# Will this change to a Trainium2 kernel pass its check?

The kernel runs 3 model parts in a row (pythia1b, helium, granmoe) on the 8 cores of one Trainium2 chip. It is written with Tile and Bass and kept as a source tree under src/, which a build step joins into one file. The check builds it, runs it in the instruction-level simulator with the race detector on, and compares the outputs with a reference. The source before the change passes.

## The change

~~~diff
--- a/src/common/setup.py
+++ b/src/common/setup.py
@@ -1,5 +1,5 @@
 from src.common import constants
-from src.common.names import BF, F32, P
+from src.common.names import ACT, BF, F32, P
 from src.common.vectors import FIRST, SECOND, Vectors
 def place(k):
     place = k.arena.place
@@ -11,6 +11,7 @@
     k.vectors = [Vectors(k, 1024, FIRST, "a"), Vectors(k, 2304, SECOND, "b")]
 def early(k):
     nc = k.nc
+    nc.scalar.preload_act_table(ACT.Sqrt)
     constants.identity(nc, k.ident[:])
     nc.vector.memset(k.eps[:, 0:1], 1e-6)
     nc.vector.memset(k.eps[:, 1:2], 1e-5)
--- a/src/pythia1b/load.py
+++ b/src/pythia1b/load.py
@@ -4,15 +4,13 @@
 def rows(k, s):
     p, x = k.py, k.ins["pythia1b_x"]
     for i in range(3):
-        for h, queue in enumerate((k.nc.scalar, k.nc.sync)):
-            cols = slice(1024 * h, 1024 * h + 1024)
-            k.stream.load(s, p.x[i], p.x[i][:, cols], x[i * P:(i + 1) * P, cols], queue)
+        k.stream.load(s, p.x[i], p.x[i][:], x[i * P:(i + 1) * P, :], k.nc.scalar)
 def angles(k):
     names = zip(k.py.angles, ("pythia1b_cos", "pythia1b_sin"))
     return [(t, t[:, :, 32 * h:32 * h + 32], k.ins[name][:, :].rearrange("(t p) n -> p t n", p=P)) for t, name in names for h in range(2)]
 def residual(k):
-    src = k.ins["pythia1b_x"][:, bass.ds(k.nc.sync.partition_id() * 256, 256)]
-    k.nc.sync.dma_start(out=k.py.xc[:], in_=src.rearrange("(t p) n -> p t n", p=P))
+    src = k.ins["pythia1b_x"][:, bass.ds(k.nc.scalar.partition_id() * 256, 256)]
+    k.nc.scalar.dma_start(out=k.py.xc[:], in_=src.rearrange("(t p) n -> p t n", p=P))
 def weights(k):
     p = k.py
     w = lambda n: k.ins["pythia1b_" + n]
--- a/src/pythia1b/norm.py
+++ b/src/pythia1b/norm.py
@@ -27,28 +27,29 @@
     evacuate.copy(k, reader, bank, done, p.xt[:, 8 * h:8 * h + 8, i * P:(i + 1) * P], bank.b.rearrange("p (c t) -> p c t", c=8))
     s.frees(bank.free, p.xt)
     s.frees(done, p.x[i])
+def scale_on_dve(k, i, h, m):
+    nc, p = k.nc, k.py
+    half = p.x[i][:, 1024 * h:1024 * h + 1024]
+    return k.dve.up(nc.vector.tensor_scalar(out=half, in0=half, scalar1=p.mv[:, i, 0:1], scalar2=p.mv[:, i, 3:4], op0=ALU.subtract, op1=ALU.mult), after=m)
 def emit(k):
     nc, p = k.nc, k.py
     act, dve = nc.scalar, nc.vector
+    scaled = []
     with Section(k) as s:
         for c in range(4):
             chunk(k, 0, c)
-        roots = [root(k, 0)]
-        scaled = []
+        m = root(k, 0)
         for i in (1, 2):
-            for c in range(4):
+            chunk(k, i, 0)
+            scaled.append(scale_on_act(k, i - 1, factors(k, i - 1, m)))
+            for c in range(1, 4):
                 chunk(k, i, c)
-                if c == 1:
-                    scaled.append(scale_on_act(k, i - 1, factors(k, i - 1, roots[-1])))
-            roots.append(root(k, i))
-            turn(k, s, i - 1, 0, scaled[i - 1], act)
-            if i == 2:
-                m = factors(k, 2, roots[2])
-                halves = [k.dve.up(dve.tensor_scalar(out=p.x[2][:, 1024 * h:1024 * h + 1024], in0=p.x[2][:, 1024 * h:1024 * h + 1024],
-                                                     scalar1=p.mv[:, 2, 0:1], scalar2=p.mv[:, 2, 3:4], op0=ALU.subtract, op1=ALU.mult), after=m) for h in range(2)]
-            turn(k, s, i - 1, 1, scaled[i - 1], (act, dve)[i - 1])
-        turn(k, s, 2, 0, halves[0], dve)
-        turn(k, s, 2, 1, halves[1], act)
+            m = root(k, i)
+        m = factors(k, 2, m)
+        halves = [scale_on_dve(k, 2, h, m) for h in range(2)]
+        for i, marks, readers in ((0, scaled[:1] * 2, (act, act)), (1, scaled[1:] * 2, (dve, dve)), (2, halves, (dve, act))):
+            for h in range(2):
+                turn(k, s, i, h, marks[h], readers[h])
         s.frees(halves[1], p.stats, p.mv)
         s.frees(scaled[1], p.mv)
 
--- a/src/pythia1b/plan.py
+++ b/src/pythia1b/plan.py
@@ -17,7 +17,7 @@
         self.mv = a("att", 5664, "mv", [P, 3, 5], F32, (1, 1))
         self.soft = a("const", 1536, "soft", [Q, 4, 4], F32, (3, 4))
         self.bias = a("const", 1600, "bias_od", [P, 2], F32, (0, 10))
-        self.xc = a("att", 0, "xc", [P, 3, 256], BF, (0, 3))
+        self.xc = a("att", 0, "xc", [P, 3, 256], BF, (2, 6))
         self.angles = [a("att", 1536 + 384 * i, f"angles{i}", [P, 3, 64], BF, (0, 1)) for i in range(2)]
         self.xct = a("att", 2304, "xct", [P, 2, ROWS], BF, (0, 10))
         self.cos = a("att", 3840, "cos", [64, ROWS], BF, (0, 2))
@@ -28,7 +28,7 @@
         self.turn = a("att", 9984, "turn", [64, 2, ROWS], F32, (2, 2))
         self.p = [a("att", 9984 + 768 * i, f"p{i}", [Q, ROWS], BF, (3, 4)) for i in range(4)]
         self.pt = [a("att", 3840, "pt_early", [P, 2, HALF], BF, (4, 4)), a("att", 13056, "pt_late", [P, 3, HALF], BF, (4, 4))]
-        self.mix = [a("att", 0, "mix_early", [P, 2, HALF], BF, (4, 9)), a("att", 4608, "mix_late", [P, 2, HALF], BF, (4, 5))]
+        self.mix = [a("att", 1536, "mix_early", [P, 2, HALF], BF, (4, 9)), a("att", 4608, "mix_late", [P, 2, HALF], BF, (4, 5))]
         self.hid = [[a("hid", 3072 * (1 - h) + 384 * f, f"hid{h}{f}", [P, HALF], BF, (4, 5) if h else (6, 9)) for f in range(FF_TILES)] for h in range(2)]
         self.part = [[a("part", 3072 * j, f"part{h}{j}", [P, 8, HALF], BF, (5, 6) if h else (9, 10)) for j in range(2)] for h in range(2)]
         self.recv = [None, [a("late", 3072 * j, f"recv1{j}", [P, 8, HALF], BF, (0, 6)) for j in range(2)]]
--- a/src/pythia1b/project.py
+++ b/src/pythia1b/project.py
@@ -1,10 +1,12 @@
 from src.common import evacuate, matmul
-from src.common.names import ALU, P
+from src.common.names import ACT, ALU, P
 from src.common.order import Section, wait
 from src.pythia1b import rotary, tables
 from src.pythia1b.config import K, ROWS, SCALE
-def affine(k, out, gain, bias, c):
+def affine(k, out, gain, bias, c, engine=None):
     nc, p = k.nc, k.py
+    if engine is nc.scalar:
+        return k.act.up(engine.activation(out=out[:, c, :], in_=p.xt[:, c, :], func=ACT.Identity, bias=k.col(bias, c), scale=k.col(gain, c)))
     return k.dve.up(nc.vector.tensor_scalar(out=out[:, c, :], in0=p.xt[:, c, :], scalar1=k.col(gain, c), scalar2=k.col(bias, c), op0=ALU.mult, op1=ALU.add))
 def side(k, s, name, m, marks=None):
     nc, p = k.nc, k.py
@@ -30,8 +32,10 @@
 def emit(k):
     p = k.py
     with Section(k) as s:
-        wait(k.nc.vector, k.vectors[0].turn(s))
-        ready = [affine(k, p.ha, "pythia1b_g_a", "pythia1b_b_a", c) for c in range(K)]
+        there = k.vectors[0].turn(s)
+        wait(k.nc.vector, there)
+        wait(k.nc.scalar, there)
+        ready = [affine(k, p.ha, "pythia1b_g_a", "pythia1b_b_a", c, k.nc.scalar if c % 3 == 2 else k.nc.vector) for c in range(K)]
         there = k.vectors[1].turn(s)
         wait(k.nc.vector, there)
         wait(k.nc.scalar, there)
@@ -48,6 +52,7 @@
         values(k, s, 1)
         done, there = values(k, s, 2)
         s.frees(hm, p.xt, p.hm)
+        s.frees(ready[14], p.xt)
         s.frees(done, p.ha, p.w_v)
         s.frees(done_k, p.w_k)
         s.frees(done_q, p.w_q)
--- a/src/schedule.py
+++ b/src/schedule.py
@@ -31,21 +31,19 @@
     with Section(k) as s:
         load.rows(k, s)
         k.stream.batch(s, k.small[0], k.vectors[0].loads(), k.nc.scalar)
-        k.stream.run(s, weights[:2])
         k.stream.batch(s, k.small[1], k.vectors[1].loads() + load.angles(k) + granmoe_load.angles(k), k.nc.sync)
-        k.stream.run(s, weights[2:])
+        k.stream.run(s, weights)
         k.stream.run(s, granmoe_load.projections(k))
-    load.residual(k)
     setup.early(k)
     norm.emit(k)
     rotation.emit(k)
     project.emit(k)
+    load.residual(k)
 def attention_and_late_rows(k):
     p = k.py
     with Section(k) as s:
         k.stream.run(s, helium_load.gate_up(k))
         scores.emit(k, s)
-        tables.residual(k, s)
         up.tiles(k, s, LATE, (0, 1))
         mix.turn(k, s, LATE)
         up.tiles(k, s, LATE, (2,))
@@ -64,6 +62,8 @@
         k.x.scatter_parts(p.recv[LATE][j][:], p.part[LATE][j][:])
 def late_exchange(k):
     p = k.py
+    with Section(k) as s:
+        tables.residual(k, s)
     with Section(k) as s:
         up.tiles(k, s, EARLY, (0, 1, 2))
         fold.tile(k, s, LATE, 0)
~~~

## Review

The diff moves the lifetime of xc in src/pythia1b/plan.py from (0, 3) to (2, 6) and moves mix_early from offset 0 to offset 1536. Which other tiles of plan.py lie in "att" at those bytes, and in which steps does each of them live?

~~~text
$ cat -n src/pythia1b/plan.py | sed -n '1,60p'
1	from src.common.names import BF, F32, P
2	from src.pythia1b.config import FF_TILES, HALF, K, Q, ROWS
3	class Plan:
4	    def __init__(self, k):
5	        a = k.arena.place
6	        self.w_k = a("early", 0, "w_k", [P, K, 256], BF, (0, 2))
7	        self.w_q = a("early", 8192, "w_q", [P, K, 256], BF, (0, 2))
8	        self.w_v = a("early", 16384, "w_v", [P, K, 256], BF, (0, 2))
9	        self.x = [a("early", 24576 + 4096 * i, f"x{i}", [P, 2048], BF, (0, 1)) for i in range(3)]
10	        self.xt = a("early", 36864, "xt", [P, K, ROWS], BF, (1, 2))
11	        self.ha = a("early", 49152, "ha", [P, K, ROWS], BF, (1, 2))
12	        self.hm = a("hm", 0, "hm", [P, K, ROWS], BF, (1, 6))
13	        self.w_o = a("mlp", 0, "w_o", [P, 2, 2048], BF, (0, 9))
14	        self.w_up = [a("mlp", 8192 * (1 + i), f"w_up{i}", [P, 4, 1024], BF, (0, 6)) for i in range(4)]
15	        self.w_down = [a("mlp", 8192 * (5 + i), f"w_down{i}", [P, 2, 2048], BF, (0, 9)) for i in range(4)]
16	        self.stats = a("att", 5376, "stats", [P, 3, 4, 6], F32, (1, 1))
17	        self.mv = a("att", 5664, "mv", [P, 3, 5], F32, (1, 1))
18	        self.soft = a("const", 1536, "soft", [Q, 4, 4], F32, (3, 4))
19	        self.bias = a("const", 1600, "bias_od", [P, 2], F32, (0, 10))
20	        self.xc = a("att", 0, "xc", [P, 3, 256], BF, (0, 3))
21	        self.angles = [a("att", 1536 + 384 * i, f"angles{i}", [P, 3, 64], BF, (0, 1)) for i in range(2)]
22	        self.xct = a("att", 2304, "xct", [P, 2, ROWS], BF, (0, 10))
23	        self.cos = a("att", 3840, "cos", [64, ROWS], BF, (0, 2))
24	        self.sin = a("att", 4608, "sin", [64, ROWS], BF, (0, 2))
25	        self.k = a("att", 5376, "k", [P, 2, ROWS], BF, (2, 4))
26	        self.q = a("att", 6912, "q", [P, 2, ROWS], BF, (2, 4))
27	        self.v = a("att", 8448, "v", [P, 3, 256], BF, (2, 4))
28	        self.turn = a("att", 9984, "turn", [64, 2, ROWS], F32, (2, 2))
29	        self.p = [a("att", 9984 + 768 * i, f"p{i}", [Q, ROWS], BF, (3, 4)) for i in range(4)]
30	        self.pt = [a("att", 3840, "pt_early", [P, 2, HALF], BF, (4, 4)), a("att", 13056, "pt_late", [P, 3, HALF], BF, (4, 4))]
31	        self.mix = [a("att", 0, "mix_early", [P, 2, HALF], BF, (4, 9)), a("att", 4608, "mix_late", [P, 2, HALF], BF, (4, 5))]
32	        self.hid = [[a("hid", 3072 * (1 - h) + 384 * f, f"hid{h}{f}", [P, HALF], BF, (4, 5) if h else (6, 9)) for f in range(FF_TILES)] for h in range(2)]
33	        self.part = [[a("part", 3072 * j, f"part{h}{j}", [P, 8, HALF], BF, (5, 6) if h else (9, 10)) for j in range(2)] for h in range(2)]
34	        self.recv = [None, [a("late", 3072 * j, f"recv1{j}", [P, 8, HALF], BF, (0, 6)) for j in range(2)]]
35	        self.recv[0] = [a("early", 8192 + 3072 * j, f"recv0{j}", [P, 8, HALF], BF, (9, 10)) for j in range(2)]
36	        self.y = [a("late", 6144 + 3072 * j, f"y{j}", [P, 8, HALF], BF, (0, 9)) for j in range(2)]
37	        self.own = [[a("small", 6144 + 768 * (1 - h) + 384 * j, f"own{h}{j}", [P, HALF], BF, (5, 10)) for j in range(2)] for h in range(2)]
38	        self.rows = [a("small", 8448 + 1024 * (1 - h), f"rows{h}", [Q, 2, 256], BF, (6, 10)) for h in range(2)]
39	        self.dram = [k.nc.dram_tensor(f"y0_rows{h}", [Q, 2, 2048], BF) for h in range(2)]
~~~

Inside plan.py, xc takes 3 * 256 * 2 = 1536 bytes at offset 0, now beside mix_early at 1536, where angles0 and angles1 also lie, with lifetime (0, 1). Which plans outside this file place tiles in "att", and which lines use xc, mix_early or tables.residual?

~~~text
$ grep -rnE '"att"|\.xct?\b|\.mix\b|\.residual\(|def place|\bangles\b' src
src/schedule.py:35:        k.stream.batch(s, k.small[1], k.vectors[1].loads() + load.angles(k) + granmoe_load.angles(k), k.nc.sync)
src/schedule.py:38:    load.residual(k)
src/schedule.py:48:        tables.residual(k, s)
src/common/arena.py:10:    "att": 14592,
src/common/arena.py:28:    def place(self, region, at, name, shape, dtype, phases):
src/common/setup.py:4:def place(k):
src/pythia1b/down.py:8:    pairs = [(p.w_o[:, m, cols], p.mix[half][:, m, :]) for m in range(HEAD_TILES)]
src/pythia1b/down.py:19:    s.frees(done, p.w_o, *p.w_down, p.mix[half], *p.hid[half])
src/pythia1b/mix.py:29:        there = evacuate.add_column(k, nc.vector, bank, done, p.mix[half][:, m, :], bank.f[:, 0:HALF], k.col("pythia1b_b_v", m))
src/pythia1b/mix.py:31:    s.frees(there, p.mix[half])
src/pythia1b/tables.py:4:def angles(k, s):
src/pythia1b/tables.py:6:    for table, t in zip(p.angles, (p.cos, p.sin)):
src/pythia1b/tables.py:18:        pairs = [(bank.b[:, i * P:(i + 1) * P], p.xc[:, i, j * P:(j + 1) * P]) for i in range(3)]
src/pythia1b/tables.py:20:        there = evacuate.copy(k, nc.vector, bank, done, p.xct[:, j, :], bank.b[:, 0:ROWS])
src/pythia1b/tables.py:21:        s.frees(done, p.xc)
src/pythia1b/tables.py:22:        s.frees(there, p.xct)
src/pythia1b/project.py:42:        wait(k.nc.vector, tables.angles(k, s))
src/pythia1b/plan.py:16:        self.stats = a("att", 5376, "stats", [P, 3, 4, 6], F32, (1, 1))
src/pythia1b/plan.py:17:        self.mv = a("att", 5664, "mv", [P, 3, 5], F32, (1, 1))
src/pythia1b/plan.py:20:        self.xc = a("att", 0, "xc", [P, 3, 256], BF, (0, 3))
src/pythia1b/plan.py:21:        self.angles = [a("att", 1536 + 384 * i, f"angles{i}", [P, 3, 64], BF, (0, 1)) for i in range(2)]
src/pythia1b/plan.py:22:        self.xct = a("att", 2304, "xct", [P, 2, ROWS], BF, (0, 10))
src/pythia1b/plan.py:23:        self.cos = a("att", 3840, "cos", [64, ROWS], BF, (0, 2))
src/pythia1b/plan.py:24:        self.sin = a("att", 4608, "sin", [64, ROWS], BF, (0, 2))
src/pythia1b/plan.py:25:        self.k = a("att", 5376, "k", [P, 2, ROWS], BF, (2, 4))
src/pythia1b/plan.py:26:        self.q = a("att", 6912, "q", [P, 2, ROWS], BF, (2, 4))
src/pythia1b/plan.py:27:        self.v = a("att", 8448, "v", [P, 3, 256], BF, (2, 4))
src/pythia1b/plan.py:28:        self.turn = a("att", 9984, "turn", [64, 2, ROWS], F32, (2, 2))
src/pythia1b/plan.py:29:        self.p = [a("att", 9984 + 768 * i, f"p{i}", [Q, ROWS], BF, (3, 4)) for i in range(4)]
src/pythia1b/plan.py:30:        self.pt = [a("att", 3840, "pt_early", [P, 2, HALF], BF, (4, 4)), a("att", 13056, "pt_late", [P, 3, HALF], BF, (4, 4))]
src/pythia1b/plan.py:31:        self.mix = [a("att", 0, "mix_early", [P, 2, HALF], BF, (4, 9)), a("att", 4608, "mix_late", [P, 2, HALF], BF, (4, 5))]
src/pythia1b/fold.py:7:    done = fold.parts(k, bank, bank.f[:, 0:HALF], [recv[:, r, :] for r in range(8)] + [p.xct[:, j, columns(half)]])
src/pythia1b/fold.py:9:    s.frees(done, recv, p.xct)
src/pythia1b/load.py:10:def angles(k):
src/pythia1b/load.py:11:    names = zip(k.py.angles, ("pythia1b_cos", "pythia1b_sin"))
src/pythia1b/load.py:15:    k.nc.sync.dma_start(out=k.py.xc[:], in_=src.rearrange("(t p) n -> p t n", p=P))
src/granmoe/mix.py:29:        there = k.dve.up(nc.vector.tensor_copy(out=p.mix[r].rearrange("p g (i d) -> p g i d", d=2)[:, :, :, d], in_=src))
src/granmoe/mix.py:32:    s.frees(there, p.mix)
src/granmoe/output.py:8:    k.mark["mix0"] = k.dve.up(nc.vector.memset(p.mix[:], 0.0))
src/granmoe/output.py:10:    s.frees(k.mark["mix0"], p.mix)
(51 lines in all)
~~~

That grep was cut at 40 of 51 lines, so it does not show a complete list; every "att" placement it showed is in plan.py, and arena.py lines 10 and 28 define region and placing. How does place record the phases?

~~~text
$ cat -n src/common/arena.py | sed -n '1,75p'
1	from concourse import mybir
2	from src.common.names import BF, F32
3	REGIONS = {
4	    "const": 2816,
5	    "late": 12288,
6	    "small": 12288,
7	    "mlp": 73728,
8	    "early": 61440,
9	    "hm": 12288,
10	    "att": 14592,
11	    "hid": 6144,
12	    "part": 12288,
13	    "tail": 4864,
14	}
15	class Arena:
16	    def __init__(self, nc):
17	        self.nc = nc
18	        self.base, at = (nc.sbuf_base + 31) // 32 * 32, 0
19	        self.guard = nc.sbuf_tensor("arena", [128, sum(REGIONS.values())], mybir.dt.uint8)
20	        self.guard.__enter__()
21	        self.start = {}
22	        for name, size in REGIONS.items():
23	            self.start[name] = at
24	            at += size
25	        self.placed = []
26	    def close(self):
27	        self.guard.__exit__(None, None, None)
28	    def place(self, region, at, name, shape, dtype, phases):
29	        size = {BF: 2, F32: 4}[dtype]
30	        for n in shape[1:]:
31	            size *= n
32	        assert at % 32 == 0 and at + size <= REGIONS[region], (name, at, size, REGIONS[region])
33	        lo = self.start[region] + at
34	        for other, a, b, life in self.placed:
35	            if lo < b and a < lo + size:
36	                assert phases[0] > life[1] or life[0] > phases[1], f"{name} {phases} meets {other} {life}"
37	        self.placed.append((name, lo, lo + size, phases))
38	        return self.nc.alloc_sbuf_tensor_at(name, shape, dtype, offset=self.base + lo)
~~~

The diff moves tables.residual from behind scores.emit to late_exchange, and load.residual behind project. Does anything in tables.py wait for the transfer into xc?

~~~text
$ cat -n src/pythia1b/tables.py | sed -n '1,40p'
1	from src.common import evacuate, transpose
2	from src.common.names import ALU, P
3	from src.pythia1b.config import ROWS
4	def angles(k, s):
5	    p = k.py
6	    for table, t in zip(p.angles, (p.cos, p.sin)):
7	        bank = k.banks.next(s)
8	        pairs = [(bank.b[0:64, i * P:(i + 1) * P], table[:, i, :]) for i in range(3)]
9	        done = transpose.into(k, bank, pairs, P)
10	        there = evacuate.copy(k, k.nc.vector, bank, done, t[:], bank.b[0:64, 0:ROWS])
11	        s.frees(done, table)
12	        s.frees(there, t)
13	    return there
14	def residual(k, s):
15	    nc, p = k.nc, k.py
16	    for j in range(2):
17	        bank = k.banks.next(s)
18	        pairs = [(bank.b[:, i * P:(i + 1) * P], p.xc[:, i, j * P:(j + 1) * P]) for i in range(3)]
19	        done = transpose.into(k, bank, pairs, P)
20	        there = evacuate.copy(k, nc.vector, bank, done, p.xct[:, j, :], bank.b[:, 0:ROWS])
21	        s.frees(done, p.xc)
22	        s.frees(there, p.xct)
23	        there = k.dve.up(nc.vector.tensor_tensor(out=p.bias[:, j:j + 1], in0=k.col("pythia1b_b_o", j), in1=k.col("pythia1b_b_down", j), op=ALU.add))
24	        s.frees(there, p.bias)
~~~

The diff uses Section, wait and frees from src/common/order.py in project.py. What does a Section do at entry and at exit, and what does frees record or enforce?

~~~text
$ cat -n src/common/order.py | sed -n '1,80p'
1	class Count:
2	    def __init__(self, tc, name):
3	        self.name, self.sem = name, tc.alloc_semaphore(name)
4	        self.n = 0
5	        self.entry = 0
6	        self.seen = {}
7	    def up(self, inst, after=None, by=1):
8	        if after is not None and after[1] > after[0].entry:
9	            inst.wait_op(after[0].sem, after[1] - after[0].entry, "sem-ge")
10	        inst.then_inc(self.sem, by)
11	        self.n += by
12	        return self, self.n
13	def wait(engine, *marks):
14	    for mark in marks:
15	        if mark is None:
16	            continue
17	        count, value = mark
18	        if value > count.entry and value > count.seen.get(engine, 0):
19	            engine.wait_ge(count.sem, value - count.entry)
20	            count.seen[engine] = value
21	class Section:
22	    def __init__(self, k):
23	        self.k, self.done, self.last, self.constants = k, {}, {}, {}
24	    def __enter__(self):
25	        for count in self.k.counts:
26	            count.entry = count.n
27	            count.seen = {}
28	        self.guard = self.k.tc.tile_critical(done=self.done)
29	        self.guard.__enter__()
30	        self.banks = {}
31	        self.k.section = self
32	        return self
33	    def frees(self, mark, *tensors):
34	        count, value = mark
35	        assert value > count.entry, "a mark from before this section"
36	        for t in tensors:
37	            before = self.last.get((t.name, count.name))
38	            self.last[t.name, count.name] = (count, max(value, before[1] if before else 0), t)
39	    def __exit__(self, *exc):
40	        if exc[0] is None:
41	            for bank in self.banks.values():
42	                if bank.free is not None and bank.free[1] > bank.free[0].entry:
43	                    self.frees(bank.free, bank.tensor)
44	            for count, value, t in self.last.values():
45	                self.done.setdefault((count.sem, value - count.entry), []).append(t[:])
46	            for count in self.k.counts:
47	                if count.n > count.entry:
48	                    self.done.setdefault((count.sem, count.n - count.entry), [])
49	            if self.done:
50	                self.done[next(iter(self.done))].extend(t[:] for t in self.constants.values())
51	            self.k.section = None
52	        return self.guard.__exit__(*exc)
~~~

order.py lines 28 and 39-52 hand tile_critical a map from semaphore counts to tiles; tables.py lines 14-24 contain no explicit wait on a transfer into xc. The affine marks in src/pythia1b/project.py now come from two counts. How do the matmuls use these marks?

~~~text
$ cat -n src/pythia1b/project.py | sed -n '1,60p'
1	from src.common import evacuate, matmul
2	from src.common.names import ALU, P
3	from src.common.order import Section, wait
4	from src.pythia1b import rotary, tables
5	from src.pythia1b.config import K, ROWS, SCALE
6	def affine(k, out, gain, bias, c):
7	    nc, p = k.nc, k.py
8	    return k.dve.up(nc.vector.tensor_scalar(out=out[:, c, :], in0=p.xt[:, c, :], scalar1=k.col(gain, c), scalar2=k.col(bias, c), op0=ALU.mult, op1=ALU.add))
9	def side(k, s, name, m, marks=None):
10	    nc, p = k.nc, k.py
11	    w, out = (p.w_k, p.k) if name == "k" else (p.w_q, p.q)
12	    bank = k.banks.next(s)
13	    wait(nc.tensor, bank.free)
14	    for c in range(K):
15	        wait(nc.tensor, marks and marks[c])
16	        inst = nc.tensor.matmul(bank.f[:, 0:ROWS], lhsT=w[:, c, m * P:(m + 1) * P], rhs=p.ha[:, c, :], start=c == 0, stop=c == K - 1)
17	    done = k.pe.up(inst)
18	    column = k.col("pythia1b_b_" + name, m)
19	    if name == "k":
20	        evacuate.add_column(k, nc.scalar, bank, done, out[:, m, :], bank.f[:, 0:ROWS], column)
21	    else:
22	        evacuate.add_then_scale(k, bank, done, out[:, m, :], bank.f[:, 0:ROWS], column, SCALE)
23	    return done, bank.free
24	def values(k, s, i):
25	    nc, p = k.nc, k.py
26	    bank = k.banks.next(s)
27	    pairs = [(p.ha[:, c, i * P:(i + 1) * P], p.w_v[:, c, :]) for c in range(K)]
28	    done = matmul.group(k, bank, bank.f[:, 0:256], pairs)
29	    return done, evacuate.copy(k, nc.scalar, bank, done, p.v[:, i, :], bank.f[:, 0:256])
30	def emit(k):
31	    p = k.py
32	    with Section(k) as s:
33	        wait(k.nc.vector, k.vectors[0].turn(s))
34	        ready = [affine(k, p.ha, "pythia1b_g_a", "pythia1b_b_a", c) for c in range(K)]
35	        there = k.vectors[1].turn(s)
36	        wait(k.nc.vector, there)
37	        wait(k.nc.scalar, there)
38	        for c in range(K):
39	            hm = affine(k, p.hm, "pythia1b_g_m", "pythia1b_b_m", c)
40	        _, k0 = side(k, s, "k", 0, ready)
41	        done_k, k1 = side(k, s, "k", 1)
42	        wait(k.nc.vector, tables.angles(k, s))
43	        _, q0 = side(k, s, "q", 0)
44	        turned_k = rotary.turn(k, s, p.k, k0)
45	        done_q, q1 = side(k, s, "q", 1)
46	        values(k, s, 0)
47	        turned_q = rotary.turn(k, s, p.q, q0)
48	        values(k, s, 1)
49	        done, there = values(k, s, 2)
50	        s.frees(hm, p.xt, p.hm)
51	        s.frees(done, p.ha, p.w_v)
52	        s.frees(done_k, p.w_k)
53	        s.frees(done_q, p.w_q)
54	        s.frees(k1, p.k)
55	        s.frees(turned_k, p.k)
56	        s.frees(turned_q, p.q, p.cos, p.sin, p.turn)
57	        s.frees(q1, p.q)
58	        s.frees(there, p.v)
59	        s.frees(done, k.swap)
~~~

The marks of two counts go to side(), which waits for them itself; values() calls matmul.group from src/common/matmul.py without marks. Which waits does that helper make?

~~~text
$ grep -rnE '.*' src/common/matmul.py
1:from src.common.order import wait
2:def group(k, bank, out, pairs, *marks):
3:    nc = k.nc
4:    wait(nc.tensor, bank.free, *marks)
5:    last = len(pairs) - 1
6:    for i, (left, right) in enumerate(pairs):
7:        inst = nc.tensor.matmul(out, lhsT=left, rhs=right, start=i == 0, stop=i == last)
8:    return k.pe.up(inst)
~~~

The norm hunk reorders chunk, root, factors and turn so that the turns of row tiles 0 and 1 are issued behind the statistics of all three. Which engines run root and factors, which marks do they wait for, and which engine copies out of each bank?

~~~text
$ cat -n src/pythia1b/norm.py | sed -n '1,56p'
1	from src.common import evacuate, transpose
2	from src.common.names import ACT, ALU, P
3	from src.common.order import Section, wait
4	def chunk(k, i, c):
5	    k.mark["stats"] = k.dve.up(k.nc.vector.bn_stats(out=k.py.stats[:, i, c, :], in_=k.py.x[i][:, 512 * c:512 * c + 512]))
6	def root(k, i):
7	    nc, p = k.nc, k.py
8	    m = k.dve.up(nc.vector.bn_aggr(out=p.mv[:, i, 0:2], in_=p.stats[:, i]), after=k.mark["stats"])
9	    wait(nc.scalar, m)
10	    return k.act.up(nc.scalar.activation(out=p.mv[:, i, 2:3], in_=p.mv[:, i, 1:2], func=ACT.Sqrt, bias=k.use(k.eps)[:, 1:2], scale=1.0))
11	def factors(k, i, m):
12	    nc, p = k.nc, k.py
13	    wait(nc.vector, m)
14	    m = k.dve.up(nc.vector.reciprocal(out=p.mv[:, i, 3:4], in_=p.mv[:, i, 2:3]))
15	    if i == 2:
16	        return m
17	    return k.dve.up(nc.vector.scalar_tensor_tensor(out=p.mv[:, i, 4:5], in0=p.mv[:, i, 0:1], scalar=-1.0, in1=p.mv[:, i, 3:4], op0=ALU.mult, op1=ALU.mult), after=m)
18	def scale_on_act(k, i, m):
19	    nc, p = k.nc, k.py
20	    wait(nc.scalar, m)
21	    return k.act.up(nc.scalar.activation(out=p.x[i][:], in_=p.x[i][:], func=ACT.Identity, bias=p.mv[:, i, 4:5], scale=p.mv[:, i, 3:4]))
22	def turn(k, s, i, h, m, reader):
23	    nc, p = k.nc, k.py
24	    bank = k.banks.next(s)
25	    pairs = [(bank.b[:, c * P:(c + 1) * P], p.x[i][:, (8 * h + c) * P:(8 * h + c + 1) * P]) for c in range(8)]
26	    done = transpose.into(k, bank, pairs, P, m)
27	    evacuate.copy(k, reader, bank, done, p.xt[:, 8 * h:8 * h + 8, i * P:(i + 1) * P], bank.b.rearrange("p (c t) -> p c t", c=8))
28	    s.frees(bank.free, p.xt)
29	    s.frees(done, p.x[i])
30	def emit(k):
31	    nc, p = k.nc, k.py
32	    act, dve = nc.scalar, nc.vector
33	    with Section(k) as s:
34	        for c in range(4):
35	            chunk(k, 0, c)
36	        roots = [root(k, 0)]
37	        scaled = []
38	        for i in (1, 2):
39	            for c in range(4):
40	                chunk(k, i, c)
41	                if c == 1:
42	                    scaled.append(scale_on_act(k, i - 1, factors(k, i - 1, roots[-1])))
43	            roots.append(root(k, i))
44	            turn(k, s, i - 1, 0, scaled[i - 1], act)
45	            if i == 2:
46	                m = factors(k, 2, roots[2])
47	                halves = [k.dve.up(dve.tensor_scalar(out=p.x[2][:, 1024 * h:1024 * h + 1024], in0=p.x[2][:, 1024 * h:1024 * h + 1024],
48	                                                     scalar1=p.mv[:, 2, 0:1], scalar2=p.mv[:, 2, 3:4], op0=ALU.subtract, op1=ALU.mult), after=m) for h in range(2)]
49	            turn(k, s, i - 1, 1, scaled[i - 1], (act, dve)[i - 1])
50	        turn(k, s, 2, 0, halves[0], dve)
51	        turn(k, s, 2, 1, halves[1], act)
52	        s.frees(halves[1], p.stats, p.mv)
53	        s.frees(scaled[1], p.mv)
~~~

norm.py orders statistics, scaling and turns by marks on both engines, and PE waits for each ready[c] in project.py line 15. Still open: the life of the columns that tables.residual reads late (k.col) and of the bias it writes, bank reuse, and load queues. Where are k.col, bias, the banks, the small tiles and the stream defined or used?

~~~text
$ grep -rnE 'p\.bias|def (col|use|next|load|run|batch|turn)\b|class (Stream|Banks|Vectors)|k\.small|self\.small|a\("small"|place\("(small|const)"|k\.ident\b|preload_act' src
src/schedule.py:14:def run(tc, ins, outs):
src/schedule.py:33:        k.stream.batch(s, k.small[0], k.vectors[0].loads(), k.nc.scalar)
src/schedule.py:35:        k.stream.batch(s, k.small[1], k.vectors[1].loads() + load.angles(k) + granmoe_load.angles(k), k.nc.sync)
src/common/transpose.py:6:        inst = nc.tensor.transpose(out, in_, k.use(k.ident)[0:rows, 0:rows])
src/common/banks.py:8:class Banks:
src/common/banks.py:12:    def next(self, section):
src/common/stream.py:3:class Stream:
src/common/stream.py:9:    def load(self, s, tensor, dst, src, queue=None):
src/common/stream.py:17:    def batch(self, s, count, loads, queue):
src/common/stream.py:21:    def run(self, s, loads):
src/common/setup.py:6:    k.ident = place("const", 0, "ident", [P, P], BF, (0, 10))
src/common/setup.py:7:    k.ones = place("const", 256, "ones", [P, P], BF, (0, 10))
src/common/setup.py:8:    k.mask = place("const", 512, "mask", [96, 192], BF, (0, 3))
src/common/setup.py:9:    k.swap = place("const", 896, "swap", [64, 64], BF, (0, 2))
src/common/setup.py:10:    k.eps = place("const", 2272, "eps", [P, 2], F32, (0, 10))
src/common/setup.py:14:    constants.identity(nc, k.ident[:])
src/common/rows.py:4:def turn(k, s, own, rows, *marks):
src/common/vectors.py:6:class Vectors:
src/common/vectors.py:11:        self.rows = place("const", at, "rows_" + set_name, [self.count, P], BF, (0, 1))
src/common/vectors.py:12:        self.cols = place("const", at + 256, "cols_" + set_name, [P, self.count], F32, (0, 10))
src/common/vectors.py:20:    def turn(self, s):
src/common/fold.py:3:    return matmul.group(k, bank, out, [(k.use(k.ident)[:], part) for part in parts_], *marks)
src/common/kernel.py:13:        self.small = [Count(tc, f"small{i}") for i in range(2)]
src/common/kernel.py:14:        self.counts = [self.pe, self.act, self.dve, self.pool, *self.small, *self.stream.lanes]
src/common/kernel.py:17:    def col(self, name, i):
src/common/kernel.py:19:    def use(self, constant):
src/pythia1b/mix.py:5:def turn(k, s, half):
src/pythia1b/norm.py:22:def turn(k, s, i, h, m, reader):
src/pythia1b/tables.py:23:        there = k.dve.up(nc.vector.tensor_tensor(out=p.bias[:, j:j + 1], in0=k.col("pythia1b_b_o", j), in1=k.col("pythia1b_b_down", j), op=ALU.add))
src/pythia1b/tables.py:24:        s.frees(there, p.bias)
src/pythia1b/plan.py:37:        self.own = [[a("small", 6144 + 768 * (1 - h) + 384 * j, f"own{h}{j}", [P, HALF], BF, (5, 10)) for j in range(2)] for h in range(2)]
src/pythia1b/plan.py:38:        self.rows = [a("small", 8448 + 1024 * (1 - h), f"rows{h}", [Q, 2, 256], BF, (6, 10)) for h in range(2)]
src/pythia1b/fold.py:8:    there = evacuate.add_column(k, nc.vector, bank, done, out[:], bank.f[:, 0:HALF], p.bias[:, j:j + 1])
src/pythia1b/fold.py:10:    s.frees(there, out, p.bias)
src/pythia1b/scores.py:12:    done = k.pe.up(nc.tensor.matmul(bank.f[0:Q, i * Q:keys], lhsT=k.use(k.ident)[0:Q, 0:Q], rhs=k.mask[:, 0:keys - i * Q], start=False, stop=True, skip_group_check=True))
src/pythia1b/rotary.py:5:def turn(k, s, t, there):
src/granmoe/mix.py:6:def turn(k, s, there):
src/granmoe/norm.py:12:        nc.tensor.matmul(out, lhsT=k.use(k.ident)[:], rhs=he.last_recv[:, r, :, :], start=r == 0, stop=False, skip_group_check=True)
src/granmoe/norm.py:14:        inst = nc.tensor.matmul(out.rearrange("p (r j t) -> p r j t", r=4, j=2)[:, :, j, :], lhsT=k.ident[:], rhs=k.py.y[j][:, 0:4, LAST], start=False, stop=j == 1, skip_group_check=True)
src/granmoe/project.py:16:def turn(k, s, there):
(48 lines in all)
~~~

vectors columns live to phase 10 in vectors.py line 12, ident likewise, and fold.py line 8 uses p.bias. Stream is in src/common/stream.py from line 3 on. Which count does each load raise, on which queue, and can merging the two runs or the two halves of x reorder these counts?

~~~text
$ cat -n src/common/stream.py | sed -n '1,50p'
1	from src.common.order import Count, wait
2	LANES = 8
3	class Stream:
4	    def __init__(self, k):
5	        self.nc = k.nc
6	        self.lanes = [Count(k.tc, f"lane{i}") for i in range(LANES)]
7	        self.last = [None] * LANES
8	        self.turn = 0
9	    def load(self, s, tensor, dst, src, queue=None):
10	        i = self.turn % LANES
11	        self.turn += 1
12	        queue = queue or self.nc.sync
13	        wait(queue, self.last[i])
14	        self.last[i] = self.lanes[i].up(queue.dma_start(out=dst, in_=src), by=16)
15	        s.frees(self.last[i], tensor)
16	        return self.last[i]
17	    def batch(self, s, count, loads, queue):
18	        for _, dst, src in loads:
19	            mark = count.up(queue.dma_start(out=dst, in_=src), by=16)
20	        s.frees(mark, *(tensor for tensor, _, _ in loads))
21	    def run(self, s, loads):
22	        for tensor, dst, src in loads:
23	            self.load(s, tensor, dst, src)
~~~

The greps showed calls in src/schedule.py at lines 33-48. Between the attention and the fold of the late rows, in which order do the sections, the exchange and the new tables.residual section stand, and does any earlier section read xct or bias?

~~~text
$ cat -n src/schedule.py | sed -n '1,80p'
1	from src.common import rows, setup
2	from src.common.exchange import Exchange
3	from src.common.kernel import Kernel
4	from src.common.order import Section
5	from src.granmoe import keys, load as granmoe_load, mix as granmoe_mix, norm as granmoe_norm, output, project as granmoe_project
6	from src.granmoe import rotation, scores as granmoe_scores
7	from src.granmoe.plan import Plan as GranmoePlan
8	from src.helium import down as helium_down, fold as helium_fold, gate, load as helium_load, norm as helium_norm
9	from src.helium.plan import Plan as HeliumPlan
10	from src.pythia1b import down, fold, load, mix, norm, project, scores, tables, up
11	from src.pythia1b.config import EARLY, LATE
12	from src.pythia1b.plan import Plan as PythiaPlan
13	EVEN, ODD = range(0, 16, 2), range(1, 16, 2)
14	def run(tc, ins, outs):
15	    k = Kernel(tc, ins, outs)
16	    setup.place(k)
17	    k.py, k.he, k.gr = PythiaPlan(k), HeliumPlan(k), GranmoePlan(k)
18	    targets = [*k.py.recv[LATE], *k.py.recv[EARLY], *k.py.y, k.he.recv, k.he.last_recv, k.gr.recv, *k.py.dram, k.he.dram]
19	    with tc.manual_schedule():
20	        k.x = Exchange(k, [t[:] if len(t.shape) < 3 or t not in (*k.py.dram, k.he.dram) else t[:, :, :] for t in targets], 14)
21	        first_rows(k)
22	        attention_and_late_rows(k)
23	        late_exchange(k)
24	        helium(k)
25	        granmoe(k)
26	        ends(k)
27	        k.x.close()
28	    k.arena.close()
29	def first_rows(k):
30	    weights = load.weights(k)
31	    with Section(k) as s:
32	        load.rows(k, s)
33	        k.stream.batch(s, k.small[0], k.vectors[0].loads(), k.nc.scalar)
34	        k.stream.run(s, weights[:2])
35	        k.stream.batch(s, k.small[1], k.vectors[1].loads() + load.angles(k) + granmoe_load.angles(k), k.nc.sync)
36	        k.stream.run(s, weights[2:])
37	        k.stream.run(s, granmoe_load.projections(k))
38	    load.residual(k)
39	    setup.early(k)
40	    norm.emit(k)
41	    rotation.emit(k)
42	    project.emit(k)
43	def attention_and_late_rows(k):
44	    p = k.py
45	    with Section(k) as s:
46	        k.stream.run(s, helium_load.gate_up(k))
47	        scores.emit(k, s)
48	        tables.residual(k, s)
49	        up.tiles(k, s, LATE, (0, 1))
50	        mix.turn(k, s, LATE)
51	        up.tiles(k, s, LATE, (2,))
52	        mix.values(k, s, LATE)
53	        up.tiles(k, s, LATE, (3,))
54	        mix.turn(k, s, EARLY)
55	        up.tiles(k, s, LATE, (4,))
56	        mix.values(k, s, EARLY)
57	        up.tiles(k, s, LATE, (5, 6, 7))
58	        s.frees(k.mark["scores"], p.q, p.k)
59	    for j, which in enumerate((EVEN, ODD)):
60	        with Section(k) as s:
61	            if j == 0:
62	                k.stream.run(s, granmoe_load.cache(k, "v"))
63	            down.tiles(k, s, LATE, which)
64	        k.x.scatter_parts(p.recv[LATE][j][:], p.part[LATE][j][:])
65	def late_exchange(k):
66	    p = k.py
67	    with Section(k) as s:
68	        up.tiles(k, s, EARLY, (0, 1, 2))
69	        fold.tile(k, s, LATE, 0)
70	    k.x.gather_tiles(p.y[0][:], p.own[LATE][0][:])
71	    with Section(k) as s:
72	        fold.tile(k, s, LATE, 1)
73	    k.x.gather_tiles(p.y[1][:], p.own[LATE][1][:])
74	    with Section(k) as s:
75	        up.tiles(k, s, EARLY, (3, 4, 5, 6, 7))
76	    with Section(k) as s:
77	        k.stream.run(s, helium_load.down(k))
78	        k.stream.run(s, granmoe_load.cache(k, "k"))
79	        k.stream.run(s, granmoe_load.output(k))
80	def helium(k):
~~~

The grep showed banks.next at line 12 of src/common/banks.py, and turn, tables.residual and side all draw banks from it. How many banks rotate?

~~~text
$ cat -n src/common/banks.py | sed -n '1,40p'
1	from src.common.names import BF, F32, P
2	class Bank:
3	    def __init__(self, nc, i):
4	        self.tensor = nc.alloc_psum_tensor(f"bank{i}", [P, 512], F32)
5	        self.f = self.tensor[:]
6	        self.b = self.tensor[:].bitcast(BF)
7	        self.free = None
8	class Banks:
9	    def __init__(self, nc):
10	        self.ring = [Bank(nc, i) for i in range(8)]
11	        self.turn = 0
12	    def next(self, section):
13	        bank = self.ring[self.turn % 8]
14	        self.turn += 1
15	        section.banks[bank.tensor.name] = bank
16	        return bank
17	    def plain(self):
18	        bank = self.ring[self.turn % 8]
19	        self.turn += 1
20	        return bank
~~~

schedule.py lines 43-75 and fold.py line 8 place the first printed use of xct and bias after the new section; banks.py shows eight banks in rotation, stream.py line 13 a wait on each lane reused within a section. Open: placements in the 11 unprinted grep lines, the body of preload_act_table, and the bank shift behind scores. Does the changed kernel pass the check?

## Verdict

1. The change moves xc and its transposes later, moves mix_early to 1536, splits affine over ACT and DVE, regroups norm and merges loads.
2. Memory: xc ends at 3 * 256 * 2 = 1536; mix_early ends at 1536 + 2 * 192 * 2 = 2304, where xct starts (HALF taken as 192, likely). angles live (0, 1) and are freed by tables.py line 11. Within plan.py nothing overlaps xc. Other plans may place tiles there; arena.py line 36 would refuse a clash. That is open.
3. xct and bias: fold.py lines 7-8 read them in sections that follow the new one; tables.py lines 22 and 24 release them. The wait for the xc transfer likely comes from Tile, as the code has none.
4. Affine, the weightiest risk: ha has two writers. PE waits for each ready[c] in project.py line 15 before the first use, and later groups follow on PE. ready[14] is the last ACT read of xt (14 % 3 = 2) and is released; hm covers DVE. ACT waits for the columns.
5. Norm: root, factors and scaling keep their waits (norm.py lines 8-20), and turns wait for the scaling mark.
6. Loads: a reused lane is waited for on its queue, stream.py line 13, across scalar and sync.
7. Banks shift by two between scores and the new section; scores.emit itself comes before the shift, and that the code behind it tolerates this is likely, not read. preload_act_table was not read either. On balance the kernel passes.

Forecast: passes.

## The check

~~~text
tile_stack_pythia1b_helium_granmoe.py: 48 modules, 1232 lines
Relative error of output 0 in the simulator: 4.121e-03
Relative error of output 1 in the simulator: 4.894e-03
Relative error of output 2 in the simulator: 4.998e-03
1 passed
~~~

## What the pass rests on

The changed kernel passed, with relative errors of at most 4.998e-03. In src/pythia1b/project.py the wait before each matmul of the first k group takes marks of ACT for c % 3 == 2 and of DVE otherwise. Does the kernel fail when PE no longer waits for the ACT marks?

The wait in side() of src/pythia1b/project.py holds PE until ha chunk c is written. Five chunks (2, 5, 8, 11, 14) are now written by ACT, and here a wait for a DVE mark in ready says nothing about ACT's progress on them, since DVE waits for none of these ACT writes. The patch takes away the ACT marks alone. PE may then read those chunks of ha while ACT is still writing them or before, since both instructions lie in the same section, where no other printed line orders the two engines on ha.

~~~diff
--- a/src/pythia1b/project.py
+++ b/src/pythia1b/project.py
@@ -14,7 +14,7 @@
     bank = k.banks.next(s)
     wait(nc.tensor, bank.free)
     for c in range(K):
-        wait(nc.tensor, marks and marks[c])
+        wait(nc.tensor, marks[c] if marks and c % 3 != 2 else None)
         inst = nc.tensor.matmul(bank.f[:, 0:ROWS], lhsT=w[:, c, m * P:(m + 1) * P], rhs=p.ha[:, c, :], start=c == 0, stop=c == K - 1)
     done = k.pe.up(inst)
     column = k.col("pythia1b_b_" + name, m)
~~~

The check should fail with a data race (RaceCondition) on ha between an ACT activation and a PE matmul in the first k group; if PE gets there first, an uninitialized read of ha may be reported instead.

~~~text
tile_stack_pythia1b_helium_granmoe.py: 48 modules, 1232 lines
E   concourse.bass_interp.WorkerRaceCondition: Worker process crashed during simulation: 1 (exit code 1), 3 (exit code 1), 4 (exit code 1), 5 (exit code 1), 6 (exit code 1), 7 (exit code 1), 8 (exit code 1)
E   Worker 1 raised bass_rust.RaceCondition: Single-core race (core 0)
E   READ(timed_kernel/ha_110) without proper synchronization with prior op WRITE(timed_kernel/ha_110) which is Activation instruction #16, but this READ is only synchronized with Activation instructions through #15.
E   Prior Instruction I-502 : ACT Activation wait:S[Pool_88]>=2 out=[dt.bfloat16@timed_kernel/ha_110_set+768:[[6144, 128], [1, 384]]] in=[dt.bfloat16@timed_kernel/xt_109_set+768:[[6144, 128], [1, 384]], dt.float32@timed_kernel/cols_a_100_set+18:[[64, 128], [1, 1]], dt.float32@timed_kernel/cols_a_100_set+2:[[64, 128], [1, 1]], 0] func=ActivationFunctionType.Identity  update:S[act]++1 layer=timed_kernel
E   Current Instruction I-541 :  PE Matmult out=[dt.float32@bank0_set:[[512, 128], [1, 384]]] in=[dt.bfloat16@timed_kernel/ha_110_set+768:[[6144, 128], [1, 384]], dt.bfloat16@timed_kernel/w_k_103_set+512:[[4096, 128], [1, 128]]] start_tensor_calc=False stop_tensor_calc=False tile_size=(128, 128) tile_position=(0, 0)  layer=timed_kernel
E   Prior WRITE AP: PhysicalAccessPattern(ap=[[6144, 128], [1, 384]], offset=768, dtype=dt.bfloat16, dynamic_ap_info=None, memref='timed_kernel/ha_110', memsetref='timed_kernel/ha_110_set', shape_register=None, bass_ap=None)
E   Current READ AP: PhysicalAccessPattern(ap=[[6144, 128], [1, 384]], offset=768, dtype=dt.bfloat16, dynamic_ap_info=None, memref='timed_kernel/ha_110', memsetref='timed_kernel/ha_110_set', shape_register=None, bass_ap=None)
E   Shadow view of prior WRITE:232
E   Shadow view of current READ:232
E   Prior Instruction Traceback:
E     File "test_sim_stack_pythia1b_helium_granmoe.py", line 1161, in test_tile_stack_pythia1b_helium_granmoe
E       _rtest()
E     File "test_sim_stack_pythia1b_helium_granmoe.py", line 867, in test_tile_stack_pythia1b_helium_granmoe
E       _ret = tile_stack_pythia1b_helium_granmoe_kernel(tc, ins, outs)
E     File "src/main.py:15, in tile_stack_pythia1b_helium_granmoe_kernel
E       schedule__run(tc, ins, outs)
E     File "src/schedule.py:21, in schedule__run
E       schedule__first_rows(k)
E     File "src/schedule.py:40, in schedule__first_rows
E       pythia1b_project__emit(k)
E     File "src/pythia1b/project.py:38, in pythia1b_project__emit
E       ready = [pythia1b_project__affine(k, p.ha, "pythia1b_g_a", "pythia1b_b_a", c, k.nc.scalar if c % 3 == 2 else k.nc.vector) for c in range(pythia1b_config__K)]
E     File "src/pythia1b/project.py:9, in pythia1b_project__affine
E       return k.act.up(engine.activation(out=out[:, c, :], in_=p.xt[:, c, :], func=common_names__ACT.Identity, bias=k.col(bias, c), scale=k.col(gain, c)))
E   Current Instruction Traceback:
E     File "test_sim_stack_pythia1b_helium_granmoe.py", line 1161, in test_tile_stack_pythia1b_helium_granmoe
E       _rtest()
E     File "test_sim_stack_pythia1b_helium_granmoe.py", line 867, in test_tile_stack_pythia1b_helium_granmoe
E       _ret = tile_stack_pythia1b_helium_granmoe_kernel(tc, ins, outs)
E     File "src/main.py:15, in tile_stack_pythia1b_helium_granmoe_kernel
E       schedule__run(tc, ins, outs)
E     File "src/schedule.py:21, in schedule__run
E       schedule__first_rows(k)
E     File "src/schedule.py:40, in schedule__first_rows
E       pythia1b_project__emit(k)
E     File "src/pythia1b/project.py:44, in pythia1b_project__emit
E       _, k0 = pythia1b_project__side(k, s, "k", 0, ready)
E     File "src/pythia1b/project.py:18, in pythia1b_project__side
E       inst = nc.tensor.matmul(bank.f[:, 0:pythia1b_config__ROWS], lhsT=w[:, c, m * common_names__P:(m + 1) * common_names__P], rhs=p.ha[:, c, :], start=c == 0, stop=c == pythia1b_config__K - 1)
E   caused by RuntimeError: in instruction I-541: OpDebugInfo(OpDebugInfoData { op_name: None, tensorizer_id: None, filename: Some("tile_stack_pythia1b_helium_granmoe.py"), lineno: Some(1003), bass_funcname: Some("pythia1b_project__side"), kernel_name: Some("test_tile_stack_pythia1b_helium_granmoe:timed_kernel"), 
E   (The other workers' errors are in this exception's `raised`, and on stderr.)
1 failed
~~~

## Why

In src/pythia1b/project.py the change splits the writes of ha: ACT writes chunk c where c % 3 == 2, and DVE writes the others. The wait in side() on marks[c] makes PE wait for the mark of each chunk's own writer before its matmul in the first k group. The changed kernel passed; with the ACT marks taken out of that wait, it failed with RaceCondition on ha, between an ACT activation and a PE matmul at element offset 768, which is chunk 2 at 384 elements each. The runs do not isolate the moves of xc, mix_early and tables.residual, the regrouped norm, the merged loads or the preloaded table. To carry away: in these runs the first k group held with PE waiting for each ha chunk's writer, and failed when the ACT-written chunks lost that wait.

Read before the verdict: src/pythia1b/plan.py:1-60, src/common/arena.py:1-75, src/pythia1b/tables.py:1-40, src/common/order.py:1-80, src/pythia1b/project.py:1-60, src/pythia1b/norm.py:1-56, src/common/stream.py:1-50, src/schedule.py:1-80, src/common/banks.py:1-40.
